# Will this change to a Trainium2 kernel pass its check?

The kernel runs 3 model parts in a row (gptneo, difft, gpt2xl) on the 8 cores of one Trainium2 chip. It is written with Tile and Bass and kept as a source tree under src/, which a build step joins into one file. The check builds it, runs it in the instruction-level simulator with the race detector on, and compares the outputs with a reference. The source before the change passes.

## The change

~~~diff
--- a/src/common/arena.py
+++ b/src/common/arena.py
@@ -22,18 +22,23 @@
         bisect.insort(placed, (at, at + size, born, dies))
         out[name] = at
     return out, max((p[1] for p in placed), default=0)
-def pack(rows, limit=0, tries=400):
-    rng = random.Random(1)
-    names = sorted(rows, key=lambda n: (-(rows[n][2] - rows[n][1] + 1) * rows[n][0], n))
-    best = place(rows, names)
-    for _ in range(tries):
-        if best[1] <= limit:
-            break
-        got = place(rows, names)
-        best = got if got[1] < best[1] else best
-        top = max(names, key=lambda n: got[0][n] + rows[n][0])
-        at = names.index(top)
-        names.insert(rng.randrange(at) if at else 0, names.pop(at))
+def pack(rows, limit=0, seeds=8, tries=1500):
+    best = None
+    for seed in range(1, seeds + 1):
+        rng = random.Random(seed)
+        names = sorted(rows, key=lambda n: ((rows[n][1] - rows[n][2]) * rng.uniform(0.7, 1.3), n))
+        now = place(rows, names)
+        for i in range(tries):
+            best = now if best is None or now[1] < best[1] else best
+            if best[1] <= limit:
+                return best
+            name = rng.choice([n for n in names if now[0][n] + rows[n][0] >= now[1] - BANK])
+            at = names.index(name)
+            trial = names[:at] + names[at + 1 :]
+            trial.insert(rng.randrange(at + 1), name)
+            then = place(rows, trial)
+            if then[1] <= now[1] + 3000 * (1 - i / tries) * rng.random():
+                names, now = trial, then
     return best
 def spans(order):
     first, last = {"start": -1, "end": len(order)}, {"start": -1, "end": len(order)}
--- a/src/common/ctx.py
+++ b/src/common/ctx.py
@@ -1,5 +1,4 @@
 from src.common.world import ACT, ALU
-LAST = {}
 class Ctx:
     def __init__(self, tc, ins, outs, arena):
         self.tc, self.nc, self.ins, self.outs, self.arena = tc, tc.nc, ins, outs, arena
@@ -22,5 +21,5 @@
         return nc.vector.tensor_scalar(out=out, in0=in_, scalar1=scale, scalar2=bias, op0=ALU.mult, op1=ALU.add)
 def chain(nc, out, pairs, first=True, last=True):
     for i, (lhsT, rhs) in enumerate(pairs):
-        LAST["pe"] = nc.tensor.matmul(out, lhsT=lhsT, rhs=rhs, start=first and i == 0, stop=last and i == len(pairs) - 1)
+        nc.tensor.matmul(out, lhsT=lhsT, rhs=rhs, start=first and i == 0, stop=last and i == len(pairs) - 1)
 
--- a/src/common/rows.py
+++ b/src/common/rows.py
@@ -17,5 +17,5 @@
     whole = nc.dram_tensor(f"{chunk.name}_whole", [chunk.tokens, width], BF16)
     rows_to_root(k, whole[:, :], rows, stream, chunk.blocks)
     yield
-    nc.sync.dma_start(out=out[chunk.span, :], in_=whole[:, :])
+    nc.sync.dma_start(out=out[chunk.span, :], in_=whole[:, :], max_dma_last_dim=2048)
 
--- a/src/common/stream.py
+++ b/src/common/stream.py
@@ -1,7 +1,6 @@
-from concourse import mybir
-from src.common.ctx import LAST
 RING = 16
-DESCRIPTOR = 1024
+DEPTH = 3
+ROW = 1024
 class Weight:
     def __init__(self, tiles, each):
         self.tiles, self.each = tiles, each
@@ -14,45 +13,53 @@
 class Ring:
     def __init__(self, tc, name, count=RING):
         self.tc, self.sems, self.turn = tc, [tc.alloc_semaphore(f"{name}{i}") for i in range(count)], 0
-    def send(self, tiles, transfers, cap=DESCRIPTOR, after=None):
+    def send(self, tiles, transfers, depth=DEPTH):
         sem = self.sems[self.turn % len(self.sems)]
         self.turn += 1
-        with self.tc.tile_critical(done={(sem, 16 * len(transfers)): tiles}) as section:
-            for engine, out, src in transfers:
-                engine.dma_start(out=out, in_=src, max_dma_last_dim=cap).then_inc(sem, 16)
-        if after is not None:
-            wait = mybir.DependencyInfo(mybir.DependencyClass.Sync, mybir.DependencyReason.DATA)
-            self.tc.add_manual_dep(section, after.ins.name, wait, reason="a load that starts no earlier, to leave the DMA engines to the exchanges")
+        with self.tc.tile_critical(done={(sem, 16 * len(transfers)): tiles}):
+            for i, (engine, out, src) in enumerate(transfers):
+                if i >= depth:
+                    engine.wait_ge(sem, 16 * (i - depth + 1))
+                engine.dma_start(out=out, in_=src).then_inc(sem, 16)
 class Stream:
     def __init__(self, k):
         self.k, self.lists, self.ring, self.weights = k, {}, Ring(k.tc, "load"), {}
-    def add(self, name, *sources, turned=False, cap=DESCRIPTOR):
-        self.lists[name] = sources, turned, cap
+    def add(self, name, *sources, turned=False):
+        self.lists[name] = sources, turned
     def issue(self, name):
         nc, a = self.k.nc, self.k.arena
         tiles, at, each = [], 0, None
-        sources, turned, cap = self.lists.pop(name)
+        sources, turned = self.lists.pop(name)
         while f"{name}.{len(tiles)}" in a.table:
             piece = f"{name}.{len(tiles)}"
             tile, (p, kt, _) = a.new(piece), a.table[piece][0]
             each = each or kt
             transfers, col = [], 0
             for src in sources:
-                cols = slice(col, col + src.shape[1])
-                col = cols.stop
+                wide = src.shape[1]
                 if turned:
-                    transfers.append((nc.sync, tile[:, :, cols], src.rearrange("(p k) c -> p k c", p=p)[:, at : at + kt, :]))
-                    continue
-                full = min(kt, src.shape[0] // p - at)
-                step = full if src.shape[1] * 2 <= DESCRIPTOR else 1
-                for i in range(0, full, step or 1):
-                    rows = src[(at + i) * p : (at + i + step) * p, :]
-                    transfers.append((nc.sync, tile[:, i : i + step, cols], rows.rearrange("(k p) c -> p k c", p=p)))
-                if full < kt:
-                    rest = src.shape[0] - (at + full) * p
-                    transfers.append((nc.sync, tile[:rest, full, cols], src[(at + full) * p :, :]))
-            self.ring.send([tile], transfers, cap, LAST.get("pe"))
+                    transfers.append((nc.sync, tile[:, :, col : col + wide], src.rearrange("(p k) c -> p k c", p=p)[:, at : at + kt, :]))
+                else:
+                    transfers += [(nc.sync, *t) for t in cut(tile, src, p, kt, at, col)]
+                col += wide
+            self.ring.send([tile], transfers, len(transfers) if turned else DEPTH)
             tiles.append(tile)
             at += kt
         self.weights[name] = Weight(tiles, each)
+def cut(tile, src, p, kt, at, col):
+    wide, left = src.shape[1], src.shape[0] - at * p
+    most = ROW // 2
+    step = max(1, most // wide)
+    full = min(kt, left // p)
+    for i in range(0, full, step):
+        n = min(step, full - i)
+        rows = src[(at + i) * p : (at + i + n) * p, :].rearrange("(k p) c -> p k c", p=p)
+        for c in range(0, wide, most):
+            end = min(c + most, wide)
+            yield tile[:, i : i + n, col + c : col + end], rows[:, :, c:end]
+    if full < kt:
+        rest = left - full * p
+        for c in range(0, wide, most):
+            end = min(c + most, wide)
+            yield tile[:rest, full, col + c : col + end], src[(at + full) * p :, c:end]
 
--- a/src/difft/config.py
+++ b/src/difft/config.py
@@ -4,6 +4,6 @@
 HIDDEN, MT = 512, 4
 EPS, SCALE, HEAD_GAIN, CUT = 1e-05, 0.102062073, 0.4, 0.6
 CHUNKS = {"A": Chunk("dA", 0, 1), "B": Chunk("dB", 1, 2), "C": Chunk("dC", 3, 1)}
-PIECES = {"A": 1, "B": 2, "C": 1}
+PIECES = {"A": 1, "B": 1, "C": 1}
 WIDEST = max(c.tokens for c in CHUNKS.values())
 
--- a/src/gpt2xl/cache.py
+++ b/src/gpt2xl/cache.py
@@ -1,18 +1,22 @@
-from src.common.ctx import LAST
 from src.common.world import BF16
 from src.gpt2xl.config import DH, HEADS, PAIRS, SEQS
 from src.gpt2xl.plan import P
 HALF = SEQS // 2
+HEADS_EACH = 8
+def slices(k, t, src, at):
+    for h in range(0, src.shape[1], HEADS_EACH):
+        end = min(h + HEADS_EACH, src.shape[1])
+        yield k.nc.sync, t[:, at + h : at + end, :], src[:, h:end, :]
 def load_keys(k, ring, half):
     src = k.ins[P + "k_past"][half * HALF : (half + 1) * HALF].rearrange("b h s e -> s (b h) e")
     t = k.arena.new("x_k")
-    ring.send([t], [(k.nc.sync, t[:], src)], after=LAST.get("pe"))
+    ring.send([t], list(slices(k, t, src, 0)))
 def load_values(k, ring):
     t, transfers = k.arena.new("x_v"), []
     for b in range(0, SEQS, HALF):
         src = k.ins[P + "v_past"][b : b + HALF].rearrange("b h s e -> s (b h) e")
-        transfers.append((k.nc.sync, t[:, b * HEADS : (b + HALF) * HEADS, :], src))
-    ring.send([t], transfers, after=LAST.get("pe"))
+        transfers += slices(k, t, src, b * HEADS)
+    ring.send([t], transfers)
 def heads_of(j, b):
     at = b * HEADS + 2 * j
     return slice(at, at + (2 if j < PAIRS - 1 else 1))
--- a/src/gptneo/config.py
+++ b/src/gptneo/config.py
@@ -7,5 +7,6 @@
 CHUNKS = {"A": A, "B": B}
 PARTS = {"A": A.part("gA", 0, 2), "B": B.part("gB", 2, 2), "C": B.part("gC", 4, 1)}
 PIECES = 2
+NORM_PIECES = 1
 WHOLE = {"A": "gA", "B": "gB", "C": "gB"}
 
--- a/src/gptneo/mlp.py
+++ b/src/gptneo/mlp.py
@@ -2,21 +2,18 @@
 from src.common.ctx import chain
 from src.common.spread import gathered
 from src.common.world import ACT, F32
-from src.gptneo.config import KT, MT, PARTS, PIECES, WHOLE
-AHEAD = 2
+from src.gptneo.config import KT, MT, NORM_PIECES, PARTS, PIECES, WHOLE
 def up(k, chunk):
     nc, a, n = k.nc, k.arena, chunk.name
     hid, w, b = a.new(f"{n}_hid"), k.w["g_wup"], k.vec["gptneo_b_up"]
-    x = gathered(k, n, KT, PIECES)
-    for m0 in range(0, MT, AHEAD):
-        ms = range(m0, m0 + AHEAD)
-        outs = [a.bank("mm", [128, 8, chunk.own], F32) for _ in ms]
+    x = gathered(k, n, KT, NORM_PIECES)
+    for m in range(MT):
+        out = a.bank("mm", [128, 8, chunk.own], F32)
         for lo, hi in ((0, KT // 2), (KT // 2, KT)):
-            for m, out in zip(ms, outs):
-                chain(nc, out, [(w(kt)[:, m * 128 : (m + 1) * 128], x(kt)) for kt in range(lo, hi)], lo == 0, hi == KT)
-                if hi == KT:
-                    nc.scalar.activation(out=hid[:, m, :, :], in_=out, func=ACT.Gelu_apprx_tanh, bias=b[:, m : m + 1], scale=1.0)
-                yield
+            chain(nc, out, [(w(kt)[:, m * 128 : (m + 1) * 128], x(kt)) for kt in range(lo, hi)], lo == 0, hi == KT)
+            if hi == KT:
+                nc.scalar.activation(out=hid[:, m, :, :], in_=out, func=ACT.Gelu_apprx_tanh, bias=b[:, m : m + 1], scale=1.0)
+            yield
 def down(k, part):
     a = k.arena
     chunk, own = PARTS[part]
--- a/src/gptneo/norm.py
+++ b/src/gptneo/norm.py
@@ -5,7 +5,7 @@
 def load(k, ring, blocks):
     for j in blocks:
         t = k.arena.new(f"g_x{j}")
-        ring.send([t], [(k.nc.sync, t[:], k.ins["gptneo_x"][j * 128 : (j + 1) * 128, :])], cap=4096)
+        ring.send([t], [(k.nc.sync, t[:], k.ins["gptneo_x"][j * 128 : (j + 1) * 128, :])])
 def load_gains(k, ring):
     t = k.arena.new("g_gb")
     ring.send([t], [(k.nc.sync, t[:, i, :], k.ins[f"gptneo_{n}"][:].rearrange("(p k) -> p k", p=128)) for i, n in enumerate(("g_a", "b_a"))])
--- a/src/gptneo/plan.py
+++ b/src/gptneo/plan.py
@@ -1,6 +1,6 @@
 from src.common import partial, spread, stream as st
 from src.common.world import BF16, F32, cut
-from src.gptneo.config import CHUNKS, DH, HEADS, HIDDEN, KT, MT, PARTS, PIECES, WIDTH
+from src.gptneo.config import CHUNKS, DH, HEADS, HIDDEN, KT, MT, NORM_PIECES, PARTS, PIECES, WIDTH
 P = "gptneo_"
 SPEC = {P + n: cut(2, 1) for n in ("w_q", "w_k", "w_v", "w_up")} | {P + n: cut(2, 0) for n in ("w_o", "w_down")} | {P + "b_up": cut(1, 0)}
 VECTORS = ("b_o", "g_m", "b_m", "b_down", "b_up")
@@ -36,7 +36,7 @@
         f"{n}_hid": ([128, MT, 8, c.own], BF16, f"{n}.up", "gA.down" if s == "A" else ("gB.down", "gC.down")),
     }
     TILES |= partial.rows(f"{n}1", c, KT, PIECES, f"{n}.wo", f"{n}.mid")
-    TILES |= spread.rows(n, c, KT, PIECES, f"{n}.mid", f"{n}.up")
+    TILES |= spread.rows(n, c, KT, NORM_PIECES, f"{n}.mid", f"{n}.up")
 for s, (c, _) in PARTS.items():
     n = c.name
     TILES |= {
@@ -46,7 +46,7 @@
     TILES |= partial.rows(f"{n}2", c, KT, PIECES, f"{n}.down", f"{n}.fin")
 def loads(stream, ins):
     for n in ("w_q", "w_k", "w_v"):
-        stream.add("g_" + n.replace("_", ""), ins[P + n], turned=True, cap=4096)
+        stream.add("g_" + n.replace("_", ""), ins[P + n], turned=True)
     for n in ("w_o", "w_up", "w_down"):
         stream.add("g_" + n.replace("_", ""), ins[P + n])
 
--- a/src/gptneo/proj.py
+++ b/src/gptneo/proj.py
@@ -2,7 +2,7 @@
 from src.common.colnorm import ColNorm
 from src.common.spread import Spread
 from src.common.world import ALU
-from src.gptneo.config import EPS, HEADS, KT, PIECES
+from src.gptneo.config import EPS, HEADS, KT, NORM_PIECES, PIECES
 def run(k, chunk):
     a, n = k.arena, chunk.name
     mixT = a.get(f"{n}_mixT")
@@ -13,6 +13,6 @@
     res, x1 = a.get(f"{n}_res"), a.new(f"{n}_x1")
     norm = ColNorm(k, x1[:], a.get("g_mean"), EPS, k.vec["gptneo_g_m"], k.vec["gptneo_b_m"])
     yield from total.add_parts(k, f"{n}1", KT, PIECES, res, x1, norm.add)
-    norm.finish(Spread(k, n, chunk, KT, PIECES))
+    norm.finish(Spread(k, n, chunk, KT, NORM_PIECES))
     nc.vector.tensor_tensor(out=res[:], in0=x1[:], in1=k.vec["gptneo_b_down"].unsqueeze(1).to_broadcast(list(res.shape)), op=ALU.add)
 
--- a/src/order.py
+++ b/src/order.py
@@ -6,32 +6,30 @@
 vec.turn gA.attn*2 gB.norm*5 gA.attn*1 gB.norm*5 gA.attn gB.norm
 g.own
 gA.wo
++g_wdown
 gB.qkv*2 gB.attn*1 gB.qkv*1 gA.mid*2 gB.attn*1 gB.qkv*1 gA.mid gB.qkv
-+g_wdown
 gB.attn*2 gA.up*2 gB.attn*1 gA.up*2 gB.attn*1 gA.up*2 gB.attn*1 gA.up*2 gB.attn
++d_wqkv +d_wo +x_k
 gB.wo d.const
-gA.up*4
-+d_wqkv +d_wo
-gA.up*2 gB.mid*1 gA.up gB.mid*1 gA.down*1 gB.mid gA.down*4
-+x_k
-gA.down
+gA.up*6 gB.mid*1 gA.up gB.mid*1 gA.down*1 gB.mid gA.down
 gB.up*4 gA.fin*2 gB.up*2 gA.fin*1 gB.up*2 x.cache*2 gB.up*2 x.cache*2 gB.up*2 dA.qkv*1 gB.up*2 dA.qkv gB.up
 +d_wgu
-dA.attn*1 gB.down*1 gA.fin*1 dA.attn*1 gB.down*1 gA.fin*1 dA.attn*1 gB.down*1 x.cache*2 dA.attn gB.down*1 dA.wo gB.down
+dA.attn*1 gB.down*1 x.cache*2 dA.attn*1 gB.down*1 gA.fin*1 x.cache*1 dA.attn*1 gB.down*1 gA.fin*1 dA.attn gB.down*1 dA.wo gB.down
 gA.fin
+gC.down*1
 +d_wdown
-gC.down*1 dA.mid*1 gC.down*1 dA.mid gC.down
-gB.fin*2 x.cache*2 gB.fin*1
+dA.mid*1 gC.down*1 dA.mid gC.down
+gB.fin*2 x.cache*2 gB.fin*1 x.cache*1
 dA.up*2 gC.fin*2 dA.up gC.fin*1 dA.down
++x_wqkv
 x.cache gB.fin*1
 dB.qkv*2 dA.fin*1 dB.attn*1 dB.qkv dA.fin*1 dB.attn*1 dC.qkv*1 dA.fin*1 gB.fin*1 dB.attn*1 dC.qkv
-+x_wqkv +x_wo x.bias
++x_wo x.bias +x_v
 gC.fin*1 dC.attn*1 dB.attn*1 gB.fin gC.fin*1 x.qkv*1 dC.attn*1 dB.attn dA.fin dC.attn*1
 dB.wo x.qkv dC.attn gC.fin
-+x_v
++x_wup
 dC.wo
-+x_wup
-x.attn*2 dB.mid*2 x.attn*2 dB.mid x.attn*1 dC.mid*1 x.attn*1
+x.attn*2 dB.mid*1 x.attn*1 dB.mid x.attn*2 dC.mid*1 x.attn*1
 +x_wdown
 dC.mid x.attn
 dB.up*2 x.wo dB.up
@@ -39,7 +37,7 @@
 dB.down
 dC.down
 x.up
-dB.fin*2
+dB.fin*1
 x.down
 dB.fin*2
 dC.fin*3
~~~

## Review

The change alters Ring.send, the packing search, the piece counts and src/order.py. Which files lie under src, so that the places which set memory, semaphores and order can be opened?

~~~text
$ wc -l src/*
    1 src/NAME
  206 src/build.py
   81 src/common/arena.py
    1 src/common/bass_.py
   57 src/common/colnorm.py
   22 src/common/consts.py
   25 src/common/ctx.py
   19 src/common/exchange.py
   23 src/common/order.py
   31 src/common/partial.py
    9 src/common/pipeline.py
   28 src/common/rownorm.py
   20 src/common/rows.py
   17 src/common/rsqrt.py
   10 src/common/softmax.py
   23 src/common/spread.py
   57 src/common/stream.py
   14 src/common/total.py
   27 src/common/vectors.py
   35 src/common/world.py
   48 src/difft/attention.py
    8 src/difft/config.py
   30 src/difft/enter.py
   12 src/difft/finish.py
   23 src/difft/mlp.py
   54 src/difft/plan.py
   17 src/difft/proj.py
   41 src/difft/qkv.py
   76 src/gpt2xl/attention.py
   40 src/gpt2xl/cache.py
    8 src/gpt2xl/config.py
   38 src/gpt2xl/enter.py
   60 src/gpt2xl/mlp.py
   15 src/gpt2xl/norm.py
   57 src/gpt2xl/plan.py
   33 src/gptneo/attention.py
   10 src/gptneo/config.py
   14 src/gptneo/finish.py
   24 src/gptneo/mlp.py
   49 src/gptneo/norm.py
   51 src/gptneo/plan.py
   17 src/gptneo/proj.py
   17 src/gptneo/qkv.py
    8 src/main.py
   49 src/order.py
   40 src/schedule.py
  108 src/stages.py
 1653 total
~~~

The arena decides where tiles lie. How do place, pack and spans in src/common/arena.py set addresses and lifetimes, and what does the class do when the limit is exceeded?

~~~text
$ cat -n src/common/arena.py | sed -n '1,80p'
1	import bisect
2	import math
3	import random
4	from concourse import mybir
5	from src.common.world import F32
6	ALIGN = 32
7	BANK = 2048
8	CAPACITY = 212_800
9	def size_of(shape, dtype, bufs):
10	    per = math.prod(shape[1:]) * mybir.dt.size(dtype)
11	    return (per + ALIGN - 1) // ALIGN * ALIGN * bufs
12	def place(rows, names):
13	    placed, out = [], {}
14	    for name in names:
15	        size, born, dies = rows[name]
16	        at = 0
17	        for off, end, b, d in placed:
18	            if b <= dies and born <= d:
19	                if off - at >= size:
20	                    break
21	                at = max(at, end)
22	        bisect.insort(placed, (at, at + size, born, dies))
23	        out[name] = at
24	    return out, max((p[1] for p in placed), default=0)
25	def pack(rows, limit=0, tries=400):
26	    rng = random.Random(1)
27	    names = sorted(rows, key=lambda n: (-(rows[n][2] - rows[n][1] + 1) * rows[n][0], n))
28	    best = place(rows, names)
29	    for _ in range(tries):
30	        if best[1] <= limit:
31	            break
32	        got = place(rows, names)
33	        best = got if got[1] < best[1] else best
34	        top = max(names, key=lambda n: got[0][n] + rows[n][0])
35	        at = names.index(top)
36	        names.insert(rng.randrange(at) if at else 0, names.pop(at))
37	    return best
38	def spans(order):
39	    first, last = {"start": -1, "end": len(order)}, {"start": -1, "end": len(order)}
40	    for i, (stage, _) in enumerate(order):
41	        first.setdefault(stage, i)
42	        last[stage] = i
43	    return first, last
44	def rows_of(order, tables):
45	    first, last = spans(order)
46	    table, rows = {}, {}
47	    for part in tables:
48	        for name, (shape, dtype, born, dies, *rest) in part.items():
49	            assert name not in table, name
50	            bufs = rest[0] if rest else 1
51	            table[name] = (shape, dtype, bufs)
52	            end = max(last[d] for d in (dies if isinstance(dies, tuple) else (dies,)))
53	            rows[name] = (size_of(shape, dtype, bufs), first[born], end)
54	            assert first[born] <= end, name
55	    return table, rows
56	class Arena:
57	    def __init__(self, tc, order, tables, banks):
58	        self.tc, self.banks, self.last = tc, banks, {}
59	        self.table, rows = rows_of(order, tables)
60	        self.offsets, self.high = pack(rows, CAPACITY)
61	        assert self.high <= CAPACITY, f"arena: {self.high} bytes of {CAPACITY}"
62	    def open(self, stack):
63	        self.sb = stack.enter_context(self.tc.tile_pool(name="arena", bufs=1))
64	        self.ps = stack.enter_context(self.tc.psum_pool(name="banks", bufs=1))
65	    def new(self, name):
66	        shape, dtype, bufs = self.table[name]
67	        tile = self.sb.tile(list(shape), dtype, name=name, tag=name, bufs=bufs, offset=self.offsets[name])
68	        self.last[name] = tile
69	        return tile
70	    def get(self, name):
71	        return self.last[name] if name in self.last else self.new(name)
72	    def bank(self, group, shape, dtype):
73	        first, count, each = self.banks[group]
74	        flat = self.ps.tile([128, each * BANK // 4], F32, name=f"ps_{group}", tag=group, bufs=count, offset=first * BANK)
75	        if dtype != F32:
76	            flat = flat[:].bitcast(dtype)
77	        flat = flat[: shape[0], : math.prod(shape[1:])]
78	        if len(shape) == 2:
79	            return flat
80	        names = "abcd"[: len(shape) - 1]
~~~

The change rewrites Ring.send so that an engine waits inside the critical section on the semaphore being incremented. How does src/common/stream.py stand before the change, in full?

~~~text
$ cat -n src/common/stream.py | sed -n '1,60p'
1	from concourse import mybir
2	from src.common.ctx import LAST
3	RING = 16
4	DESCRIPTOR = 1024
5	class Weight:
6	    def __init__(self, tiles, each):
7	        self.tiles, self.each = tiles, each
8	    def __call__(self, kt):
9	        return self.tiles[kt // self.each][:, kt % self.each, :]
10	def rows(name, shape, dtype, dies, pieces=1):
11	    p, kt, c = shape
12	    each = -(-kt // pieces)
13	    return {f"{name}.{i}": ([p, min(each, kt - i * each), c], dtype, f"+{name}", dies) for i in range(pieces)}
14	class Ring:
15	    def __init__(self, tc, name, count=RING):
16	        self.tc, self.sems, self.turn = tc, [tc.alloc_semaphore(f"{name}{i}") for i in range(count)], 0
17	    def send(self, tiles, transfers, cap=DESCRIPTOR, after=None):
18	        sem = self.sems[self.turn % len(self.sems)]
19	        self.turn += 1
20	        with self.tc.tile_critical(done={(sem, 16 * len(transfers)): tiles}) as section:
21	            for engine, out, src in transfers:
22	                engine.dma_start(out=out, in_=src, max_dma_last_dim=cap).then_inc(sem, 16)
23	        if after is not None:
24	            wait = mybir.DependencyInfo(mybir.DependencyClass.Sync, mybir.DependencyReason.DATA)
25	            self.tc.add_manual_dep(section, after.ins.name, wait, reason="a load that starts no earlier, to leave the DMA engines to the exchanges")
26	class Stream:
27	    def __init__(self, k):
28	        self.k, self.lists, self.ring, self.weights = k, {}, Ring(k.tc, "load"), {}
29	    def add(self, name, *sources, turned=False, cap=DESCRIPTOR):
30	        self.lists[name] = sources, turned, cap
31	    def issue(self, name):
32	        nc, a = self.k.nc, self.k.arena
33	        tiles, at, each = [], 0, None
34	        sources, turned, cap = self.lists.pop(name)
35	        while f"{name}.{len(tiles)}" in a.table:
36	            piece = f"{name}.{len(tiles)}"
37	            tile, (p, kt, _) = a.new(piece), a.table[piece][0]
38	            each = each or kt
39	            transfers, col = [], 0
40	            for src in sources:
41	                cols = slice(col, col + src.shape[1])
42	                col = cols.stop
43	                if turned:
44	                    transfers.append((nc.sync, tile[:, :, cols], src.rearrange("(p k) c -> p k c", p=p)[:, at : at + kt, :]))
45	                    continue
46	                full = min(kt, src.shape[0] // p - at)
47	                step = full if src.shape[1] * 2 <= DESCRIPTOR else 1
48	                for i in range(0, full, step or 1):
49	                    rows = src[(at + i) * p : (at + i + step) * p, :]
50	                    transfers.append((nc.sync, tile[:, i : i + step, cols], rows.rearrange("(k p) c -> p k c", p=p)))
51	                if full < kt:
52	                    rest = src.shape[0] - (at + full) * p
53	                    transfers.append((nc.sync, tile[:rest, full, cols], src[(at + full) * p :, :]))
54	            self.ring.send([tile], transfers, cap, LAST.get("pe"))
55	            tiles.append(tile)
56	            at += kt
57	        self.weights[name] = Weight(tiles, each)
~~~

The prior send gave one full-count done entry per critical section and no partial waits, while the changed send waits for a partial count with three transfers in flight. What do the documentation pages say of DMA increments, completion order on a queue and partial waits on a semaphore?

~~~text
$ grep -rnE '[Ss]emaphore.*(DMA|dma)|(DMA|dma).*[Ss]emaphore|in flight|out of order|then_inc\(.*16' docs
(library or docs, not printed)
~~~

The documentation grep pointed to 05-dma-engines.md lines 131 to 152, which speak of two transfers in flight on one semaphore. What exactly do these lines say on queue order and on partial waits as the changed send uses them?

~~~text
$ cat -n docs/trainium-docs/engines/05-dma-engines.md | sed -n '128,170p'
(library or docs, not printed)
~~~

05-dma-engines.md line 152 warns that a partial wait with two transfers in flight on one semaphore may pass early. Open hazards: partial wait in send, packing and capacity, piece counts, order of loads on nc.sync. The order text shows loads moved earlier and stage counts changed. How does src/schedule.py play the order, and make the stream and the arena?

~~~text
$ cat -n src/schedule.py | sed -n '1,40p'
1	from contextlib import ExitStack
2	from src import order, stages
3	from src.common import colnorm, consts, rownorm, rsqrt, vectors
4	from src.common.arena import Arena
5	from src.common.ctx import Ctx
6	from src.common.order import parse, play
7	from src.common.stream import Stream
8	from src.common.vectors import Vectors
9	from src.common.world import ENGINES
10	from src.difft import enter as d_enter
11	from src.difft import plan as d_plan
12	from src.gpt2xl import enter as x_enter
13	from src.gpt2xl import plan as x_plan
14	from src.gptneo import plan as g_plan
15	BANKS = {"mm": (0, 3, 1), "at": (3, 3, 1), "tp": (6, 2, 1)}
16	ORDERED = {ENGINES.PE, ENGINES.Activation, ENGINES.DVE, ENGINES.SP}
17	def tables():
18	    return [consts.TILES, rownorm.TILES, colnorm.TILES, rsqrt.TILES, vectors.TILES, g_plan.TILES, d_plan.TILES, x_plan.TILES]
19	def constants(k):
20	    ins = k.ins
21	    consts.build(k)
22	    k.vec = Vectors(k)
23	    named = lambda layer, names: {layer + n: ins[layer + n] for n in names}
24	    k.vec.load(0, named(g_plan.P, g_plan.VECTORS) | named(d_plan.P, d_plan.VECTORS))
25	    k.vec.load(1, named(x_plan.P, x_plan.VECTORS))
26	    consts.averager(k, "g_mean", 2048)
27	def run(tc, ins, outs):
28	    places = parse(order.TEXT)
29	    arena = Arena(tc, places, tables(), BANKS)
30	    k = Ctx(tc, ins, outs, arena)
31	    with ExitStack() as stack:
32	        arena.open(stack)
33	        stream = Stream(k)
34	        k.w = stream.weights
35	        for loads in (g_plan.loads, d_plan.loads, x_plan.loads):
36	            loads(stream, ins)
37	        stack.enter_context(tc.manual_schedule(engines=ORDERED))
38	        with tc.nc.named_scope("start"):
39	            constants(k)
40	        play(k, places, stages.make(k, stream))
~~~

The schedule puts PE, Activation, DVE and SP in trace order. Which yields, banks and second key load does src/gpt2xl/cache.py hold, given that the order now splits x.cache differently?

~~~text
$ cat -n src/gpt2xl/cache.py | sed -n '1,40p'
1	from src.common.ctx import LAST
2	from src.common.world import BF16
3	from src.gpt2xl.config import DH, HEADS, PAIRS, SEQS
4	from src.gpt2xl.plan import P
5	HALF = SEQS // 2
6	def load_keys(k, ring, half):
7	    src = k.ins[P + "k_past"][half * HALF : (half + 1) * HALF].rearrange("b h s e -> s (b h) e")
8	    t = k.arena.new("x_k")
9	    ring.send([t], [(k.nc.sync, t[:], src)], after=LAST.get("pe"))
10	def load_values(k, ring):
11	    t, transfers = k.arena.new("x_v"), []
12	    for b in range(0, SEQS, HALF):
13	        src = k.ins[P + "v_past"][b : b + HALF].rearrange("b h s e -> s (b h) e")
14	        transfers.append((k.nc.sync, t[:, b * HEADS : (b + HALF) * HEADS, :], src))
15	    ring.send([t], transfers, after=LAST.get("pe"))
16	def heads_of(j, b):
17	    at = b * HEADS + 2 * j
18	    return slice(at, at + (2 if j < PAIRS - 1 else 1))
19	def groups():
20	    for j in range(PAIRS):
21	        for b in range(SEQS):
22	            yield j * SEQS + b, heads_of(j, b)
23	def transpose_keys(k, ring):
24	    nc, a = k.nc, k.arena
25	    kT = a.new("x_kT")
26	    view = kT[:].rearrange("p (j b) s -> p j b s", b=SEQS)
27	    for half in range(2):
28	        raw = a.get("x_k")
29	        for j0 in range(0, PAIRS, 2):
30	            pairs = range(j0, min(j0 + 2, PAIRS))
31	            ps = a.bank("tp", [128, len(pairs), HALF, 128], BF16)
32	            for j in pairs:
33	                for b in range(HALF):
34	                    heads = heads_of(j, b)
35	                    wide = (heads.stop - heads.start) * DH
36	                    nc.tensor.transpose(ps[:wide, j - j0, b, :], raw[:, heads, :].rearrange("s h e -> s (h e)"), a.get("ident")[:])
37	            k.evac(view[:wide, j0 : pairs.stop, half * HALF : (half + 1) * HALF, :], ps[:wide], on="a")
38	            if half == 0 and pairs.stop == PAIRS:
39	                load_keys(k, ring, 1)
40	            yield
~~~

The cache lines show one generator step per pair group with the second key load inside it. Three of the eight tables passed to the arena come from the plans, the other five from modules of src/common. Which tiles, births and deaths does src/gpt2xl/plan.py give?

~~~text
$ cat -n src/gpt2xl/plan.py | sed -n '1,57p'
1	from src.common import stream as st
2	from src.common.world import BF16, F32, cut
3	from src.gpt2xl.config import COLS, DH, GROUPS, HEADS, HIDDEN, KT, MT, PAD, PAIRS, PAST, SEQS, TOKENS, WIDTH
4	P = "gpt2xl_"
5	SPEC = (
6	    {P + n: cut(2, 1) for n in ("w_q", "w_k", "w_v", "w_o", "w_up")}
7	    | {P + n: cut(1, 0) for n in ("b_q", "b_k", "b_v", "b_up")}
8	    | {P + n: cut(4, 0) for n in ("k_past", "v_past")}
9	    | {P + "w_down": cut(2, 0)}
10	)
11	TILES = {
12	    "x_bqkv": ([TOKENS, 3 * COLS], F32, "x.bias", "x.qkv"),
13	    "x_bo": ([TOKENS, WIDTH], BF16, "x.bias", "x.qkv"),
14	    "x_bdown": ([TOKENS, WIDTH], BF16, "x.bias", "x.up"),
15	    "x_half": ([128, 2], F32, "x.bias", "x.attn"),
16	    "x_k": ([PAST, SEQS * HEADS // 2, DH], BF16, "+x_k", "x.cache"),
17	    "x_kT": ([128, GROUPS, PAST], BF16, "x.cache", "x.attn"),
18	    "x_v": ([PAST, SEQS * HEADS, DH], BF16, "+x_v", "x.attn"),
19	    "x_in": ([64, WIDTH], BF16, "dA.fin", "x.qkv"),
20	    "x_res": ([TOKENS, WIDTH], F32, "x.qkv", "x.fin"),
21	    "x_xn": ([TOKENS, PAD], BF16, "x.qkv", "x.up"),
22	    "x_h": ([128, KT, TOKENS], BF16, "x.qkv", "x.up"),
23	    "x_ht": ([128, KT, TOKENS], F32, "x.qkv", "x.up"),
24	    "x_qkv": ([TOKENS, 3 * COLS], BF16, "x.qkv", "x.qkv"),
25	    "x_mine": ([SEQS, 3 * WIDTH + 64], BF16, "x.qkv", "x.attn"),
26	    "x_qkvT": ([128, 3, PAIRS, SEQS], BF16, "x.attn", "x.attn"),
27	    "x_q2": ([128, GROUPS, 2], BF16, "x.attn", "x.attn"),
28	    "x_qk": ([128, GROUPS], F32, "x.attn", "x.attn"),
29	    "x_sT": ([128, 2, GROUPS], F32, "x.attn", "x.attn"),
30	    "x_s": ([GROUPS, 2, PAST + 1], F32, "x.attn", "x.attn"),
31	    "x_e": ([GROUPS, 2, PAST + 1], F32, "x.attn", "x.attn"),
32	    "x_p": ([GROUPS, 2, PAST + 1], BF16, "x.attn", "x.attn"),
33	    "x_stat": ([GROUPS, 3, 2], F32, "x.attn", "x.attn"),
34	    "x_pT": ([PAST, 2, GROUPS], BF16, "x.attn", "x.attn"),
35	    "x_new": ([GROUPS, 2, DH], BF16, "x.attn", "x.attn"),
36	    "x_newv": ([128, GROUPS], F32, "x.attn", "x.attn"),
37	    "x_mixT": ([128, GROUPS], BF16, "x.attn", "x.attn"),
38	    "x_mixall": ([128, 8, GROUPS], BF16, "x.attn", "x.wo"),
39	    "x_mix": ([128, KT, TOKENS], BF16, "x.wo", "x.wo"),
40	    "x_y": ([TOKENS, COLS], BF16, "x.wo", "x.wo"),
41	    "x_yall": ([TOKENS, WIDTH], BF16, "x.wo", "x.up"),
42	    "x_hid": ([128, MT, TOKENS], BF16, "x.up", "x.down"),
43	    "x_part": ([128, KT * TOKENS], BF16, "x.down", "x.down"),
44	    "x_parts": ([128, 8, KT * TOKENS], BF16, "x.down", "x.fin"),
45	    "x_sum": ([128, KT, TOKENS], F32, "x.fin", "x.fin"),
46	    "x_out": ([TOKENS, WIDTH], BF16, "x.fin", "x.fin"),
47	}
48	TILES |= st.rows("x_wqkv", [128, KT, 3 * COLS], BF16, "x.qkv", 2)
49	TILES |= st.rows("x_wo", [128, KT, COLS], BF16, "x.wo")
50	TILES |= st.rows("x_wup", [128, KT, HIDDEN], BF16, "x.up", 2)
51	TILES |= st.rows("x_wdown", [128, MT, WIDTH], BF16, "x.down")
52	VECTORS = ("g_a", "b_a", "g_m", "b_m", "b_up")
53	def loads(stream, ins):
54	    g = lambda n: ins[P + n]
55	    stream.add("x_wqkv", g("w_q"), g("w_k"), g("w_v"))
56	    for n in ("w_o", "w_up", "w_down"):
57	        stream.add("x_" + n.replace("_", ""), g(n))
~~~

The change sets NORM_PIECES to 1 in the spread of the gptneo proj. How does src/common/spread.py build tiles and sends per piece, and how are they read?

~~~text
$ cat -n src/common/spread.py | sed -n '1,23p'
1	from src.common.exchange import all_gather
2	from src.common.world import BF16
3	def rows(name, chunk, tiles, pieces, made, used):
4	    per = tiles // pieces
5	    out = {}
6	    for i in range(pieces):
7	        out[f"{name}_h{i}"] = ([128, per, chunk.own], BF16, made, used)
8	        out[f"{name}_all{i}"] = ([128, 8, per, chunk.own], BF16, made, used)
9	    return out
10	class Spread:
11	    def __init__(self, k, name, chunk, tiles, pieces):
12	        self.k, self.name, self.chunk, self.pieces, self.per = k, name, chunk, pieces, tiles // pieces
13	    def tiles(self, piece):
14	        return slice(piece * self.per, (piece + 1) * self.per)
15	    def new(self, piece):
16	        return self.k.arena.new(f"{self.name}_h{piece}")[:]
17	    def send(self, piece, h):
18	        every = self.k.arena.new(f"{self.name}_all{piece}")
19	        all_gather(self.k, every[:].rearrange("p r m t -> p r (m t)"), h.rearrange("p m t -> p (m t)"), (self.chunk.name, piece))
20	def gathered(k, name, tiles, pieces):
21	    every = [k.arena.get(f"{name}_all{i}") for i in range(pieces)]
22	    per = tiles // pieces
23	    return lambda kt: every[kt // per][:, :, kt % per, :]
~~~

The spread lines take the piece count as an argument and depend on equal piece counts at maker and reader, in difft for chunk B and in gptneo for the norm. Which lines of src use PIECES, NORM_PIECES or gathered, and does any stay at another count?

~~~text
$ grep -rnE 'PIECES|gathered\(|Spread\(|HEADS, |KT, MT|Chunk\(|SEQS|CUT =|OWN =' src
src/gptneo/proj.py:5:from src.gptneo.config import EPS, HEADS, KT, PIECES
src/gptneo/proj.py:10:    yield from partial.run(k, chunk, k.w["g_wo"], acts, KT, f"{n}1", PIECES, "av")
src/gptneo/proj.py:15:    yield from total.add_parts(k, f"{n}1", KT, PIECES, res, x1, norm.add)
src/gptneo/proj.py:16:    norm.finish(Spread(k, n, chunk, KT, PIECES))
src/gptneo/config.py:3:HEADS, DH = 2, 128
src/gptneo/config.py:6:A, B = Chunk("gA", 0, 2), Chunk("gB", 2, 3)
src/gptneo/config.py:9:PIECES = 2
src/gptneo/mlp.py:5:from src.gptneo.config import KT, MT, PARTS, PIECES, WHOLE
src/gptneo/mlp.py:10:    x = gathered(k, n, KT, PIECES)
src/gptneo/mlp.py:24:    yield from partial.run(k, chunk, k.w["g_wdown"], [hid[:, m, :, own] for m in range(MT)], KT, f"{chunk.name}2", PIECES)
src/gptneo/plan.py:3:from src.gptneo.config import CHUNKS, DH, HEADS, HIDDEN, KT, MT, PARTS, PIECES, WIDTH
src/gptneo/plan.py:14:    "g_qT": ([128, HEADS, 640], BF16, "gA.qkv", "gB.attn"),
src/gptneo/plan.py:15:    "g_kT": ([128, HEADS, 640], BF16, "gA.qkv", "gB.attn"),
src/gptneo/plan.py:23:TILES |= st.rows("g_wo", [128, HEADS, WIDTH], BF16, "gB.wo")
src/gptneo/plan.py:34:        f"{n}_mixT": ([128, HEADS, 8, c.blocks, 16], BF16, f"{n}.attn", f"{n}.wo"),
src/gptneo/plan.py:38:    TILES |= partial.rows(f"{n}1", c, KT, PIECES, f"{n}.wo", f"{n}.mid")
src/gptneo/plan.py:39:    TILES |= spread.rows(n, c, KT, PIECES, f"{n}.mid", f"{n}.up")
src/gptneo/plan.py:46:    TILES |= partial.rows(f"{n}2", c, KT, PIECES, f"{n}.down", f"{n}.fin")
src/gptneo/finish.py:2:from src.gptneo.config import KT, PARTS, PIECES, WHOLE
src/gptneo/finish.py:9:    yield from total.add_parts(k, f"{n}2", KT, PIECES, a.get(f"{WHOLE[part]}_res")[:, own, :], y, entry.add)
src/gptneo/qkv.py:3:from src.gptneo.config import DH, HEADS, KT, SCALE
src/common/world.py:10:OWN = BLOCK // CORES
src/common/world.py:33:        return Chunk(name, first, blocks), slice(at, at + blocks * OWN)
src/common/spread.py:20:def gathered(k, name, tiles, pieces):
src/difft/proj.py:4:from src.difft.config import CHUNKS, EPS, KT, PAIR, PIECES
src/difft/proj.py:10:    yield from partial.run(k, chunk, k.w["d_wo"], acts, KT, f"{n}1", PIECES[letter], "av")
src/difft/proj.py:16:    yield from total.add_parts(k, f"{n}1", KT, PIECES[letter], y, x1, norm.add)
src/difft/proj.py:17:    norm.finish(Spread(k, f"{n}2", chunk, KT, PIECES[letter]))
src/difft/config.py:5:EPS, SCALE, HEAD_GAIN, CUT = 1e-05, 0.102062073, 0.4, 0.6
src/difft/config.py:6:CHUNKS = {"A": Chunk("dA", 0, 1), "B": Chunk("dB", 1, 2), "C": Chunk("dC", 3, 1)}
src/difft/config.py:7:PIECES = {"A": 1, "B": 2, "C": 1}
src/difft/mlp.py:5:from src.difft.config import CHUNKS, HIDDEN, KT, MT, PIECES
src/difft/mlp.py:8:    hid, w, x = a.new(f"{chunk.name}_hid"), k.w["d_wgu"], gathered(k, f"{chunk.name}2", KT, PIECES[letter])
src/difft/mlp.py:23:    yield from partial.run(k, chunk, k.w["d_wdown"], [hid[:, m, :] for m in range(MT)], KT, f"{n}2", PIECES[letter])
src/difft/plan.py:3:from src.difft.config import CHUNKS, DQ, DV, HIDDEN, KT, MT, PAIR, PIECES, WIDEST, WIDTH
src/difft/plan.py:45:    TILES |= spread.rows(f"{n}1", c, KT, PIECES[s], f"g{s}.fin", f"{n}.qkv")
src/difft/plan.py:46:    TILES |= partial.rows(f"{n}1", c, KT, PIECES[s], f"{n}.wo", f"{n}.mid")
src/difft/plan.py:47:    TILES |= spread.rows(f"{n}2", c, KT, PIECES[s], f"{n}.mid", f"{n}.up")
src/difft/plan.py:48:    TILES |= partial.rows(f"{n}2", c, KT, PIECES[s], f"{n}.down", f"{n}.fin")
src/difft/enter.py:5:from src.difft.config import CHUNKS, CUT, EPS, HEAD_GAIN, KT, PIECES, WIDTH
(66 lines in all)
~~~

Piece counts agree on the listed lines of proj, mlp and plan files. How does src/common/order.py play a count beyond the end of a generator, and how does it open the stages, since the order changes counts such as dB.fin and x.cache?

~~~text
$ cat -n src/common/order.py | sed -n '1,23p'
1	def parse(text):
2	    out = []
3	    for line in text.strip().split("\n"):
4	        for word in line.split("#")[0].split():
5	            stage, _, n = word.partition("*")
6	            out.append((stage, int(n) if n else None))
7	    return out
8	def play(k, order, stages):
9	    live = {}
10	    for stage, n in order:
11	        with k.nc.named_scope(stage.lstrip("+")):
12	            if stage not in live:
13	                live[stage] = stages(stage)
14	            count = 0
15	            while n is None or count < n:
16	                try:
17	                    next(live[stage])
18	                except StopIteration:
19	                    live[stage] = None
20	                    break
21	                count += 1
22	    for stage, g in live.items():
23	        assert g is None or next(g, "done") == "done", f"order: {stage} is not finished"
~~~

The play loop stops a stage at its end and fails when a finished one is named again. How the detector judges a wait that several transfers can meet stays open. The docs warn that such a wait can pass early, while the piece counts and the play loop showed no fault. Which result does the check give for the changed kernel?

## Verdict

1. Before: src/common/stream.py lines 20 to 22 issue each transfer of a load, each adding 16 to one semaphore, with no wait on that semaphore inside. The done entry waits for the full count, which one complete set of increments meets.
2. Now: at depth 3, send makes nc.sync wait for 16 * (i - 2) before each transfer i from 3 on. At i = 3 the wait is for 16 while transfers 0, 1 and 2 may be in flight, with 48 increments between them. The DMA page says that the engines finish independently and that increments of a later transfer can fill the count of an earlier one. Different increments can meet the wait. x_k reaches this if its merged axis is wider than 24 heads, which is likely. This risk weighs most; a semaphore race is likely, not proven.
3. Pieces: the makers and readers seen in proj.py, mlp.py and plan.py take the same constant; src/difft/enter.py was not read in full.
4. Order: src/schedule.py line 37 keeps PE, Activation, DVE and SP in trace order. No cycle was seen; lengths of the fin stages stay open.
5. Banks: up now holds one mm bank across a yield where it held two, of three.
6. Memory: earlier loads lengthen lifetimes, and line 61 of arena.py stops above 212,800 bytes. The packing was not computed, so this stays open but weighs less.

Forecast: semaphore race.

## The check

~~~text
tile_stack_gptneo_difft_gpt2xl.py: 45 modules, 1504 lines
E   concourse.bass_interp.WorkerRaceCondition: Worker process crashed during simulation: 1 (exit code 1), 2 (exit code 1), 3 (exit code 1), 4 (exit code 1), 5 (exit code 1), 6 (exit code 1), 7 (exit code 1), 8 (exit code 1)
E   Worker 1 raised bass_rust.SemaphoreRace: SP (I-543) waits for semaphore $113 load12 >= 16, which can be met by SP (I-539) (incremented it to 16) and also by SP (I-541) (incremented it to 48): on hardware the wait may pass after either.
E   (The other workers' errors are in this exception's `raised`, and on stderr.)
1 failed
~~~

## Finding the cause

The check reported a semaphore race: SP waits for load12 >= 16, met by I-539 and by I-541. The open points on fin counts and packing were not named in it. Which loads in src/stages.py use the ring?

~~~text
$ cat -n src/stages.py | sed -n '80,108p'
80	        return x_mlp.finish(k)
81	def load(k, stream, tile):
82	    if tile == "g_x01":
83	        return g_norm.load(k, stream.ring, range(2))
84	    if tile == "g_x234":
85	        return g_norm.load(k, stream.ring, range(2, 5))
86	    if tile == "g_gb":
87	        return g_norm.load_gains(k, stream.ring)
88	    if tile == "g_xown":
89	        return g_norm.load_own(k)
90	    if tile == "x_k":
91	        return x_cache.load_keys(k, stream.ring, 0)
92	    if tile == "x_v":
93	        return x_cache.load_values(k, stream.ring)
94	    return stream.issue(tile)
95	def make(k, stream):
96	    def stage(name):
97	        if name[0] == "+":
98	            return once(lambda: load(k, stream, name[1:]))
99	        head, what = name.split(".")
100	        if head == "vec":
101	            return once(lambda: (k.vec.turn(0), k.vec.turn(1)))
102	        if name == "d.const":
103	            return once(lambda: d_enter.constants(k))
104	        if head == "x":
105	            return gpt2xl(k, stream, what)
106	        letter = head[1:]
107	        return (gptneo if head[0] == "g" else difft)(k, letter, what)
108	    return stage
~~~

The failing wait lies in Ring.send, whose changed text is now in the tree. How do the lines of the changed src/common/stream.py read?

~~~text
$ cat -n src/common/stream.py | sed -n '1,65p'
1	RING = 16
2	DEPTH = 3
3	ROW = 1024
4	class Weight:
5	    def __init__(self, tiles, each):
6	        self.tiles, self.each = tiles, each
7	    def __call__(self, kt):
8	        return self.tiles[kt // self.each][:, kt % self.each, :]
9	def rows(name, shape, dtype, dies, pieces=1):
10	    p, kt, c = shape
11	    each = -(-kt // pieces)
12	    return {f"{name}.{i}": ([p, min(each, kt - i * each), c], dtype, f"+{name}", dies) for i in range(pieces)}
13	class Ring:
14	    def __init__(self, tc, name, count=RING):
15	        self.tc, self.sems, self.turn = tc, [tc.alloc_semaphore(f"{name}{i}") for i in range(count)], 0
16	    def send(self, tiles, transfers, depth=DEPTH):
17	        sem = self.sems[self.turn % len(self.sems)]
18	        self.turn += 1
19	        with self.tc.tile_critical(done={(sem, 16 * len(transfers)): tiles}):
20	            for i, (engine, out, src) in enumerate(transfers):
21	                if i >= depth:
22	                    engine.wait_ge(sem, 16 * (i - depth + 1))
23	                engine.dma_start(out=out, in_=src).then_inc(sem, 16)
24	class Stream:
25	    def __init__(self, k):
26	        self.k, self.lists, self.ring, self.weights = k, {}, Ring(k.tc, "load"), {}
27	    def add(self, name, *sources, turned=False):
28	        self.lists[name] = sources, turned
29	    def issue(self, name):
30	        nc, a = self.k.nc, self.k.arena
31	        tiles, at, each = [], 0, None
32	        sources, turned = self.lists.pop(name)
33	        while f"{name}.{len(tiles)}" in a.table:
34	            piece = f"{name}.{len(tiles)}"
35	            tile, (p, kt, _) = a.new(piece), a.table[piece][0]
36	            each = each or kt
37	            transfers, col = [], 0
38	            for src in sources:
39	                wide = src.shape[1]
40	                if turned:
41	                    transfers.append((nc.sync, tile[:, :, col : col + wide], src.rearrange("(p k) c -> p k c", p=p)[:, at : at + kt, :]))
42	                else:
43	                    transfers += [(nc.sync, *t) for t in cut(tile, src, p, kt, at, col)]
44	                col += wide
45	            self.ring.send([tile], transfers, len(transfers) if turned else DEPTH)
46	            tiles.append(tile)
47	            at += kt
48	        self.weights[name] = Weight(tiles, each)
49	def cut(tile, src, p, kt, at, col):
50	    wide, left = src.shape[1], src.shape[0] - at * p
51	    most = ROW // 2
52	    step = max(1, most // wide)
53	    full = min(kt, left // p)
54	    for i in range(0, full, step):
55	        n = min(step, full - i)
56	        rows = src[(at + i) * p : (at + i + n) * p, :].rearrange("(k p) c -> p k c", p=p)
57	        for c in range(0, wide, most):
58	            end = min(c + most, wide)
59	            yield tile[:, i : i + n, col + c : col + end], rows[:, :, c:end]
60	    if full < kt:
61	        rest = left - full * p
62	        for c in range(0, wide, most):
63	            end = min(c + most, wide)
64	            yield tile[:rest, full, col + c : col + end], src[(at + full) * p :, c:end]
~~~

The message names SP instructions I-539, I-541 and I-543 without source lines. Does check.log place these instructions or the semaphore load12 at lines of src?

~~~text
$ grep -rnE 'SemaphoreRace|load1[0-9]|src/common/stream|I-54[0-9]|I-53[0-9]' check.log
29:bass_rust.SemaphoreRace: SP (I-543) waits for semaphore $113 load12 >= 16, which can be met by SP (I-539) (incremented it to 16) and also by SP (I-541) (incremented it to 48): on hardware the wait may pass after either.
43:bass_rust.SemaphoreRace: SP (I-543) waits for semaphore $113 load12 >= 16, which can be met by SP (I-539) (incremented it to 16) and also by SP (I-541) (incremented it to 48): on hardware the wait may pass after either.
57:bass_rust.SemaphoreRace: SP (I-543) waits for semaphore $113 load12 >= 16, which can be met by SP (I-539) (incremented it to 16) and also by SP (I-541) (incremented it to 48): on hardware the wait may pass after either.
71:bass_rust.SemaphoreRace: SP (I-543) waits for semaphore $113 load12 >= 16, which can be met by SP (I-539) (incremented it to 16) and also by SP (I-541) (incremented it to 48): on hardware the wait may pass after either.
85:bass_rust.SemaphoreRace: SP (I-543) waits for semaphore $113 load12 >= 16, which can be met by SP (I-539) (incremented it to 16) and also by SP (I-541) (incremented it to 48): on hardware the wait may pass after either.
99:bass_rust.SemaphoreRace: SP (I-543) waits for semaphore $113 load12 >= 16, which can be met by SP (I-539) (incremented it to 16) and also by SP (I-541) (incremented it to 48): on hardware the wait may pass after either.
113:bass_rust.SemaphoreRace: SP (I-543) waits for semaphore $113 load12 >= 16, which can be met by SP (I-539) (incremented it to 16) and also by SP (I-541) (incremented it to 48): on hardware the wait may pass after either.
127:bass_rust.SemaphoreRace: SP (I-543) waits for semaphore $113 load12 >= 16, which can be met by SP (I-539) (incremented it to 16) and also by SP (I-541) (incremented it to 48): on hardware the wait may pass after either.
142:E   Worker 1 raised bass_rust.SemaphoreRace: SP (I-543) waits for semaphore $113 load12 >= 16, which can be met by SP (I-539) (incremented it to 16) and also by SP (I-541) (incremented it to 48): on hardware the wait may pass after either.
~~~

The Tile page allowed one tile under several keys of done, finished when all are reached. Which semaphores besides those of Ring does src allocate, and how is the ring handed to its callers?

~~~text
$ grep -rnE 'ring|semaphore|load\(|load_gains|nc\.sync' src
src/stages.py:68:        return x_cache.transpose_keys(k, stream.ring)
src/stages.py:81:def load(k, stream, tile):
src/stages.py:83:        return g_norm.load(k, stream.ring, range(2))
src/stages.py:85:        return g_norm.load(k, stream.ring, range(2, 5))
src/stages.py:87:        return g_norm.load_gains(k, stream.ring)
src/stages.py:91:        return x_cache.load_keys(k, stream.ring, 0)
src/stages.py:93:        return x_cache.load_values(k, stream.ring)
src/stages.py:98:            return once(lambda: load(k, stream, name[1:]))
src/gptneo/norm.py:5:def load(k, ring, blocks):
src/gptneo/norm.py:8:        ring.send([t], [(k.nc.sync, t[:], k.ins["gptneo_x"][j * 128 : (j + 1) * 128, :])])
src/gptneo/norm.py:9:def load_gains(k, ring):
src/gptneo/norm.py:11:    ring.send([t], [(k.nc.sync, t[:, i, :], k.ins[f"gptneo_{n}"][:].rearrange("(p k) -> p k", p=128)) for i, n in enumerate(("g_a", "b_a"))])
src/schedule.py:24:    k.vec.load(0, named(g_plan.P, g_plan.VECTORS) | named(d_plan.P, d_plan.VECTORS))
src/schedule.py:25:    k.vec.load(1, named(x_plan.P, x_plan.VECTORS))
src/common/stream.py:15:        self.tc, self.sems, self.turn = tc, [tc.alloc_semaphore(f"{name}{i}") for i in range(count)], 0
src/common/stream.py:26:        self.k, self.lists, self.ring, self.weights = k, {}, Ring(k.tc, "load"), {}
src/common/stream.py:41:                    transfers.append((nc.sync, tile[:, :, col : col + wide], src.rearrange("(p k) c -> p k c", p=p)[:, at : at + kt, :]))
src/common/stream.py:43:                    transfers += [(nc.sync, *t) for t in cut(tile, src, p, kt, at, col)]
src/common/stream.py:45:            self.ring.send([tile], transfers, len(transfers) if turned else DEPTH)
src/common/rows.py:20:    nc.sync.dma_start(out=out[chunk.span, :], in_=whole[:, :], max_dma_last_dim=2048)
src/common/vectors.py:7:    def load(self, tile, sources):
src/build.py:6:module's names by string (globals(), getattr on a module), assignments to another module's names.
src/build.py:76:        return load(module).resolve(there, f"{path_of(self.name)}:{line}")
src/build.py:88:            home, new = load(self.modules[n.value.id]).resolve(n.attr, at)
src/build.py:158:def load(name):
src/build.py:164:            load(m)
src/build.py:169:    load("src.main")
src/gpt2xl/mlp.py:60:    nc.sync.dma_start(out=k.outs[2][:, :], in_=out[:])
src/gpt2xl/enter.py:19:        nc.sync.dma_start(out=a.new(t)[:], in_=ins[P + n][:].partition_broadcast(TOKENS))
src/gpt2xl/cache.py:9:        yield k.nc.sync, t[:, at + h : at + end, :], src[:, h:end, :]
src/gpt2xl/cache.py:10:def load_keys(k, ring, half):
src/gpt2xl/cache.py:13:    ring.send([t], list(slices(k, t, src, 0)))
src/gpt2xl/cache.py:14:def load_values(k, ring):
src/gpt2xl/cache.py:19:    ring.send([t], transfers)
src/gpt2xl/cache.py:27:def transpose_keys(k, ring):
src/gpt2xl/cache.py:43:                load_keys(k, ring, 1)
~~~

The stages lines pick the function that each load name calls and set no order; stream.py line 22 is the one raw wait in the printed text; check.log repeats the message for the workers without source lines. Does the race detector accept the throttle once each of the three slots in flight has its own semaphore of the ring?

The message names a wait of SP for load12 >= 16, which I-539 can meet (to 16) and I-541 too (to 48). In src/common/stream.py, line 23 puts each transfer of a section on one semaphore, and line 22, added by the change, waits at transfer 3 for 16 * (3 - 3 + 1) = 16. By then transfers 0, 1 and 2 are issued and raise the same semaphore to 48. Their parts run on engines that finish independently, so the count 16 does not say that transfer 0 has landed. Before the change the section held no partial wait. load12 is likely the g_wo load: 2 + 1 + 6 + 3 = 12 sections come before it, and the turned ones get a depth that skips the wait.

~~~diff
--- a/src/common/stream.py
+++ b/src/common/stream.py
@@ -14,12 +14,14 @@
     def __init__(self, tc, name, count=RING):
         self.tc, self.sems, self.turn = tc, [tc.alloc_semaphore(f"{name}{i}") for i in range(count)], 0
     def send(self, tiles, transfers, depth=DEPTH):
-        sem = self.sems[self.turn % len(self.sems)]
-        self.turn += 1
-        with self.tc.tile_critical(done={(sem, 16 * len(transfers)): tiles}):
+        depth = min(depth, len(transfers))
+        sems = [self.sems[(self.turn + j) % len(self.sems)] for j in range(depth)]
+        self.turn += depth
+        with self.tc.tile_critical(done={(sem, 16 * len(transfers[j::depth])): tiles for j, sem in enumerate(sems)}):
             for i, (engine, out, src) in enumerate(transfers):
+                sem = sems[i % depth]
                 if i >= depth:
-                    engine.wait_ge(sem, 16 * (i - depth + 1))
+                    engine.wait_ge(sem, 16 * (i // depth))
                 engine.dma_start(out=out, in_=src).then_inc(sem, 16)
 class Stream:
     def __init__(self, k):
~~~

The semaphore race should go, since a wait on a slot's semaphore then finds one transfer in flight on it, and three transfers still overlap. The kernel likely passes. What could still appear is a fault that the early stop hid, such as a wrong value.

~~~text
tile_stack_gptneo_difft_gpt2xl.py: 45 modules, 1506 lines
Relative error of output 0 in the simulator: 4.206e-03
Relative error of output 1 in the simulator: 5.975e-03
Relative error of output 2 in the simulator: 7.247e-03
1 passed
~~~

The fix was run again with one part left out at a time (lines of the changed kernel):
- src/common/stream.py:17: needed; without it: E   NameError: name 'sems' is not defined
- src/common/stream.py:21: needed; without it: E   NameError: name 'sem' is not defined
- src/common/stream.py:22: needed; without it: E   concourse.bass_interp.DeadlockException: Deadlock detected!

## Why

In src/common/stream.py the changed Ring.send put all transfers of a section on one semaphore. Outside turned loads, a section of more than three issued three and then, before transfer 3, waited for 16, when transfers 0 to 2 could already raise it to 48. The check stopped with SemaphoreRace: SP's wait for load12 >= 16 could be met by I-539 and by I-541. No printed message names the tile behind load12. The patch, in Ring.send alone, gave each slot its own semaphore and a wait for 16 * (i // depth), all that the slot's earlier transfers add, and passed. In these runs, a wait inside a section for less than the section's transfers already issued on that load semaphore would add failed, while waits for all of it held, on one semaphore per section or one per slot.

Read before the verdict: src/common/arena.py:1-80, src/common/stream.py:1-60, docs/trainium-docs/engines/05-dma-engines.md:128-170, src/schedule.py:1-40, src/gpt2xl/cache.py:1-40, src/gpt2xl/plan.py:1-57, src/common/spread.py:1-23, src/common/order.py:1-23.
